# Will this change to a Trainium2 kernel pass its check?

The kernel runs 3 model parts in a row (pythia, phi, minicpm) on the 8 cores of one Trainium2 chip. It is written with Tile and Bass and kept as a source tree under src/, which a build step joins into one file. The check builds it, runs it in the instruction-level simulator with the race detector on, and compares the outputs with a reference. The source before the change passes.

## The change

~~~diff
--- a/src/common/stream.py
+++ b/src/common/stream.py
@@ -1,5 +1,5 @@
 from src.common.order import hold
-RING = 12
+RING = 8
 class Load:
     def __init__(self, tiles, *pieces, row=None):
         self.tiles, self.pieces, self.row = tiles if isinstance(tiles, list) else [tiles], pieces, row
--- a/src/minicpm/loads.py
+++ b/src/minicpm/loads.py
@@ -43,7 +43,6 @@
     k.stream.run("absorbed", loads, after, FLIGHT)
 def load_main(k, after):
     k.stream.run("main", k.wg.loads(k.ins["w_gate"], k.ins["w_up"]), after)
-    k.stream.flush(late=True)
 def _down(k, tiles, first):
     src = k.ins["w_down"][0 : KT_F * P, :].rearrange("(p t) n -> p t n", p=P)
     return [Load(tile_, (tile_[:], src[:, t : t + 1])) for t, tile_ in enumerate(tiles, first)]
@@ -53,6 +52,7 @@
     k.wd = Sliced(WD_CUTS, [*k.wd_late, *k.wd_early])
     rest = Load(k.wdr, (k.wdr[:], k.ins["w_down"][KT_F * P :, :]))
     k.stream.run("w_down", [rest, *_down(k, k.wd_late[:1], 0)], after)
+    k.stream.flush(late=True)
 def load_down_rest(k, after):
     k.stream.run("w_down_rest", _down(k, k.wd_late[1:], 1), after)
 
--- a/src/minicpm/plan.py
+++ b/src/minicpm/plan.py
@@ -14,7 +14,7 @@
 )
 IDLE = dict(
     latents=(0, 1), queries=(4, 2), received=(2, 1), keys_2a=(6, 1), keys_2b=(4, 1),
-    keys_3a=(6, 1), tail=(3, 1), context=(2, 1), before_fetch=(5, 4), mix=(2, 8), x2=(0, 10), activation=(2, 4),
+    keys_3a=(6, 1), tail=(3, 1), context=(2, 1), before_fetch=(5, 4), mix=(2, 8), x2=(0, 8), activation=(2, 4),
     hid=(2, 1), shares=(0, 6),
 )
 def plan():
--- a/src/phi/plan.py
+++ b/src/phi/plan.py
@@ -6,7 +6,7 @@
     live = Lives("phi")
     live.banks(spread=[7], up=[0, 1, 2, 3, 4, 5])
     live.banks(qk=[6, 0], v=[3, 4], turned_heads=[2, 5], scores=[6, 5, 0, 1], probs=[6, 0], values=[1, 6], mix=[0, 1])
-    live.banks(chunk=[7, 2, 5, 3, 4, 0, 1, 0])
+    live.banks(chunk=[7, 2, 5, 3, 4, 0, 1, 0, 0])
     live("pythia.down", "head", columns=[P, 2, KD])
     live("pythia.down", "up", wup=WUP_CUTS.tiles(FL), bout=[P, 2, NL])
     live("pythia.down", "v", bqkv=[P, 3, NL])
--- a/src/phi/weave.py
+++ b/src/phi/weave.py
@@ -75,8 +75,10 @@
     down_first(k, 0, 6, range(3, 5))
     down_first(k, 6, JT - 2)
     down_last(k, JT - 2)
-def out(k, following):
+def out(k, following, prepare):
     k.part.append(k.part_last)
-    down_rest(k, *range(CHUNKS - 1))
+    down_rest(k, 0)
+    prepare()
+    down_rest(k, *range(1, CHUNKS - 1))
     return finish_first(k, following)
 
--- a/src/schedule.py
+++ b/src/schedule.py
@@ -50,8 +50,8 @@
         phi_weave.down(phi, lambda: minicpm_weave.repeat_angles(minicpm))
         settled = phi.exchange.settle()
         stage("phi.out", minicpm_loads.load_absorbed, minicpm, settled)
-        stage("minicpm.head", minicpm_weave.prepare, minicpm)
-        arrived = phi_weave.out(phi, minicpm)
+        prepare = lambda: minicpm_weave.prepare(minicpm)
+        arrived = stage("minicpm.head", phi_weave.out, phi, minicpm, prepare)
         fill = phi_down.last_chunk(phi)
         minicpm_weave.head(minicpm, phi, fill)
         stage("minicpm.query", minicpm_loads.load_down_early, minicpm, arrived)
~~~

## Review

The change shrinks RING from 12 to 8, moves a flush, shifts IDLE x2, adds a chunk bank and moves prepare. What does src/common/stream.py do with RING, flush and late?

~~~text
$ cat -n src/common/stream.py | sed -n '1,80p'
1	from src.common.order import hold
2	RING = 12
3	class Load:
4	    def __init__(self, tiles, *pieces, row=None):
5	        self.tiles, self.pieces, self.row = tiles if isinstance(tiles, list) else [tiles], pieces, row
6	class Stream:
7	    def __init__(self, tc):
8	        self.tc, self.nc, self.turn, self.stores, self.late = tc, tc.nc, 0, [], []
9	        self.sems = [tc.alloc_semaphore(f"bulk{n}") for n in range(RING)]
10	        self.row_sems = [tc.alloc_semaphore(f"rows{n}") for n in range(2)]
11	        self.ranks = {}
12	    def run(self, name, loads, after=None, flight=RING):
13	        sp, done, counts = self.nc.sync, {}, [0] * RING
14	        begun = self.turn
15	        with self.tc.tile_critical(name=name, done=done):
16	            if after is not None:
17	                hold(self.tc, self.tc.active_crit_inst, after, "stream gate")
18	            for load in loads:
19	                n, before = self.turn % RING, (self.turn - flight) % RING
20	                if self.turn - flight >= begun:
21	                    sp.wait_ge(self.sems[before], counts[before])
22	                for out, in_ in load.pieces:
23	                    sp.dma_start(out=out, in_=in_, max_dma_last_dim=load.row).then_inc(self.sems[n], 16)
24	                counts[n] += 16 * len(load.pieces)
25	                done.setdefault((self.sems[n], counts[n]), []).extend(load.tiles)
26	                self.turn += 1
27	        self.flush()
28	    def flush(self, late=False, after=None):
29	        for out, in_ in [*self.stores, *(self.late if late else [])]:
30	            store = self.store_now(self.nc.sync, out, in_)
31	            if after is not None:
32	                hold(self.tc, store.ins, after, "store gate")
33	        self.stores, self.late = [], [] if late else self.late
34	    def piece(self, out, in_, engine=None):
35	        return (engine or self.nc.sync).dma_start(out=out, in_=in_)
36	    def rows(self, name, tiles, pieces):
37	        sem = self.row_sems[0]
38	        self.row_sems.reverse()
39	        with self.tc.tile_critical(name=name, done={(sem, 16 * len(pieces)): tiles}):
40	            for out, in_ in pieces:
41	                self.nc.scalar.dma_start(out=out, in_=in_).then_inc(sem, 16)
42	    def rank(self, engine):
43	        if id(engine) not in self.ranks:
44	            self.ranks[id(engine)] = engine.partition_id()
45	        return self.ranks[id(engine)]
46	    def store(self, out, in_, late=False):
47	        (self.late if late else self.stores).append((out, in_))
48	    def store_now(self, engine, out, in_):
49	        return engine.dma_start(out=out, in_=in_, cond=self.rank(engine) == 0)
~~~

Stream.run takes semaphore n as turn modulo RING, waits on slot (turn - flight) modulo RING for counts[before] when turn - flight is at least begun, and starts counts at zero in each run. Hazard one: a flight above 8 would wait on a newer load's count. What is FLIGHT, and which runs pass it, in src/minicpm/loads.py?

~~~text
$ cat -n src/minicpm/loads.py | sed -n '1,75p'
1	from src.common.base import P
2	from src.common.stream import Load
3	from src.common.transpose import as_row, load_columns
4	from src.common.weights import Sliced, model_slices
5	from src.minicpm.config import BL, C, KT_F, ROW_COS, ROW_GC, ROW_SIN, WD_CUTS, WD_EARLY, WQ_CUTS
6	FLIGHT = 4
7	def load_small(k):
8	    load_columns(k, k.gat, "g_a")
9	    rows = k.rows
10	    k.stream.rows("angles", [rows], [
11	        (rows[:, ROW_COS : ROW_COS + 16], k.ins["cos"][:, :]), (rows[:, ROW_SIN : ROW_SIN + 16], k.ins["sin"][:, :]),
12	        (rows[:, ROW_GC : ROW_GC + C], as_row(k.ins["g_c"])),
13	    ])
14	def load_g_m(k):
15	    load_columns(k, k.gmt, "g_m")
16	def _cut(tile_, out, src, pieces):
17	    n = out.shape[1] // pieces
18	    return [Load(tile_, (out[:, a : a + n], src[:, a : a + n])) for a in range(0, n * pieces, n)]
19	def _latents(k, i):
20	    src = k.ins["lat_past"].rearrange("b (p t) c -> b p (t c)", p=P)[i]
21	    return Load(k.lat[i], (k.lat[i][:].rearrange("p t c -> p (t c)"), src))
22	def _rot(k, pair):
23	    src = k.ins["rot_past"][2 * pair : 2 * pair + 2].rearrange("b (p t) r -> (b p) (t r)", t=32)
24	    return Load(k.rot[pair], (k.rot[pair][:].rearrange("p t r -> p (t r)"), src))
25	def load_front(k):
26	    columns = lambda t, n: t[:, 0 : n * 480].rearrange("p (t n) -> p t n", t=n)
27	    w_q = [
28	        Load(t, (columns(t, b - a), model_slices(k.ins["w_q"], a, b)))
29	        for t, (a, b) in zip(k.wq, WQ_CUTS.cuts)
30	    ]
31	    w_uk = Load(k.wuk, (k.wuk[:], k.ins["w_uk"].rearrange("(p k) h e -> p k (h e)", p=P)))
32	    w_kv = Load(k.wkv, (k.wkv[:], model_slices(k.ins["w_kv"], 0, 20)))
33	    k.stream.run("front", [w_q[0], w_uk, w_kv, *w_q[1:]])
34	def load_cache(k):
35	    k.stream.run("cache", [_rot(k, 0), _latents(k, 0), _latents(k, 1), _rot(k, 1), _latents(k, 2)])
36	def load_absorbed(k, after):
37	    latents = k.ins["lat_past"].rearrange("b (p t) c -> b p (t c)", p=P)[BL - 1]
38	    w_uv = k.ins["w_uv"].rearrange("(p k) h e -> p (k h e)", p=P)
39	    w_o = k.ins["w_o"].rearrange("(j q c) n -> q j (c n)", j=4, c=5)
40	    loads = _cut(k.lat[BL - 1], k.lat[BL - 1][:].rearrange("p t c -> p (t c)"), latents, 4)
41	    loads += _cut(k.wuv, k.wuv[:].rearrange("p k h e -> p (k h e)"), w_uv, 5)
42	    loads += [Load(k.wo, (k.wo[:, j].rearrange("p c n -> p (c n)"), w_o[:, j])) for j in range(4)]
43	    k.stream.run("absorbed", loads, after, FLIGHT)
44	def load_main(k, after):
45	    k.stream.run("main", k.wg.loads(k.ins["w_gate"], k.ins["w_up"]), after)
46	    k.stream.flush(late=True)
47	def _down(k, tiles, first):
48	    src = k.ins["w_down"][0 : KT_F * P, :].rearrange("(p t) n -> p t n", p=P)
49	    return [Load(tile_, (tile_[:], src[:, t : t + 1])) for t, tile_ in enumerate(tiles, first)]
50	def load_down_early(k, after):
51	    k.stream.run("w_down_early", _down(k, k.wd_early, KT_F - WD_EARLY), after)
52	def load_down(k, after):
53	    k.wd = Sliced(WD_CUTS, [*k.wd_late, *k.wd_early])
54	    rest = Load(k.wdr, (k.wdr[:], k.ins["w_down"][KT_F * P :, :]))
55	    k.stream.run("w_down", [rest, *_down(k, k.wd_late[:1], 0)], after)
56	def load_down_rest(k, after):
57	    k.stream.run("w_down_rest", _down(k, k.wd_late[1:], 1), after)
~~~

FLIGHT is 4 in src/minicpm/loads.py line 6 and is passed at line 43; the other runs there take the default RING, so no flight there exceeds 8. Hazard two: semaphores restarted at zero per run may overlap between runs, and what resets them in between is not shown by src/common/stream.py. Which pages of docs/ speak of tile_critical with done?

~~~text
$ grep -rnE 'done=|tile_critical' docs
(library or docs, not printed)
~~~

The diff alters src/phi/weave.py out and the place where prepare is called; its stage stays minicpm.head. What do the lines of src/phi/weave.py do around out, and which arguments do they pass?

~~~text
$ cat -n src/phi/weave.py | sed -n '1,80p'
1	from src.common.base import CHUNKS, P
2	from src.common.heads import JT, NQ, REST, mix_transpose, sum_biases
3	from src.common.partials import chunk_banks
4	from src.common.transpose import copy
5	from src.phi.attention import mix_values, scores, transpose_p, transpose_qk
6	from src.phi.config import NT
7	from src.phi.down import down_first, down_last, down_rest, finish_first, residual
8	from src.phi.loads import load_down, load_qkv, load_wo
9	from src.phi.norm import finish_stats, gains_as_tokens, normalize, spread_stats
10	from src.phi.qkv import angles, finish_qk, finish_v, project_qk, project_v
11	from src.phi.up import finish_up, open_up, project_up, save_up
12	def head(k):
13	    k.qk_acc, k.v_acc, k.s = ([None] * NT for _ in range(3))
14	    gains_as_tokens(k)
15	    finish_stats(k)
16	def up(k, beside):
17	    load_qkv(k)
18	    load_down(k)
19	    open_up(k)
20	    project_up(k, 0, 3)
21	    sum_biases(k)
22	    copy(k, "g", k.bupf[:], k.bup[:])
23	    angles(k)
24	    spread_stats(k)
25	    project_up(k, 3, 18)
26	    for g in range(5):
27	        normalize(k, g)
28	    beside()
29	    project_up(k, 18, 20, by_feature=True)
30	    save_up(k)
31	def qk(k):
32	    k.pool.memset(k.wo[2][REST:, :], 0.0)
33	    load_wo(k)
34	    project_qk(k, 0, 0, 1, 2, 3)
35	    project_qk(k, 1, 0)
36	    project_qk(k, 0, 4)
37	    finish_up(k, 0, 5)
38	    finish_qk(k, 0)
39	    finish_up(k, 5, 7)
40	    project_qk(k, 1, 1, 2)
41	    transpose_qk(k, 0)
42	    project_qk(k, 1, 3)
43	    scores(k, 0)
44	    project_qk(k, 1, 4)
45	def v(k):
46	    k.pool.memset(k.mix[:, :, NQ:], 0.0)
47	    k.pool.memset(k.mixR[REST:, :], 0.0)
48	    k.rest_of = lambda tt: k.mixR[:, tt * P : (tt + 1) * P]
49	    finish_qk(k, 1)
50	    project_v(k, 0, 0, 18)
51	    transpose_qk(k, 1)
52	    project_v(k, 0, 18, 20)
53	    project_v(k, 1, 0, 4)
54	    scores(k, 1)
55	    finish_v(k, 0)
56	    project_v(k, 1, 4, 20)
57	    finish_v(k, 1)
58	def down(k, beside):
59	    k.acc0, k.part = chunk_banks(k, CHUNKS), [k.part_first]
60	    transpose_p(k, 0)
61	    down_first(k, 0, 1, range(3))
62	    transpose_p(k, 1)
63	    down_first(k, 1, 2, range(3))
64	    mix_values(k, 0)
65	    down_first(k, 2, 3, range(3))
66	    mix_values(k, 1)
67	    mix_transpose(k, 0)
68	    finish_up(k, 7, 8)
69	    down_first(k, 3, 4, range(3))
70	    mix_transpose(k, 1)
71	    finish_up(k, 8, 10)
72	    residual(k)
73	    beside()
74	    down_first(k, 4, 6, range(3))
75	    down_first(k, 0, 6, range(3, 5))
76	    down_first(k, 6, JT - 2)
77	    down_last(k, JT - 2)
78	def out(k, following):
79	    k.part.append(k.part_last)
80	    down_rest(k, *range(CHUNKS - 1))
~~~

The banks that the diff alters are set in src/phi/plan.py, where chunk gets a ninth entry. What does the plan say of the chunk banks and of the stages until which each tile lives?

~~~text
$ cat -n src/phi/plan.py | sed -n '1,60p'
1	from src.common.arena import Lives
2	from src.common.base import D, F32, KD, N_CORES, NL, P
3	from src.common.heads import E, FL, HL, JT, NQ
4	from src.phi.config import DOWN_EARLY, GROUP, ROT, T, NT, WQKV_CUTS, WUP_CUTS
5	def plan():
6	    live = Lives("phi")
7	    live.banks(spread=[7], up=[0, 1, 2, 3, 4, 5])
8	    live.banks(qk=[6, 0], v=[3, 4], turned_heads=[2, 5], scores=[6, 5, 0, 1], probs=[6, 0], values=[1, 6], mix=[0, 1])
9	    live.banks(chunk=[7, 2, 5, 3, 4, 0, 1, 0])
10	    live("pythia.down", "head", columns=[P, 2, KD])
11	    live("pythia.down", "up", wup=WUP_CUTS.tiles(FL), bout=[P, 2, NL])
12	    live("pythia.down", "v", bqkv=[P, 3, NL])
13	    live("pythia.down", "qk", xg=[[P, KD, P + 2], [P, KD, P]])
14	    live("pythia.down", "up", F32, gbf=[P, KD, 2])
15	    live("pythia.down", "up", F32, stats=[[P, N_CORES * 6]] * NT)
16	    live("head", "up", F32, mv=[P, NT, 2], s32=[P, 2, NT])
17	    live("up", "qk", F32, scaled=[P, GROUP, T])
18	    live("up", "qk", F32, copies=2, shifts=[P, GROUP, T])
19	    live("head", "up", s16=[[P, 2, NT]] * 2)
20	    live("up", "up", bup=[P, JT])
21	    live("up", "v", wqk=WQKV_CUTS.tiles(NQ, 2))
22	    live("up", "v", hT=[P, KD, T], wv=WQKV_CUTS.tiles(NQ), cos=[P, NT, ROT], sin=[P, NT, ROT])
23	    live("up", "minicpm.query", wdown_first=[[P, D]] * DOWN_EARLY)
24	    live("qk", "minicpm.query", wdown_last=[[P, D]] * (JT - DOWN_EARLY))
25	    live("up", "down", F32, spread=[P, 2, T], saved=[P, JT, NT, P + 2], up_bias=[P, JT], bupf=[P, JT], bsum=[P, NL])
26	    live("up", "v", F32, cos2=[P, NT, 2 * ROT], sin2=[P, NT, 2 * ROT])
27	    live("qk", "v", F32, neg=[P, NT, HL])
28	    live("qk", "v", F32, full=[P, 2, NQ], rot_a=[P, 2, HL, 2 * ROT], rot_b=[P, 2, HL, 2 * ROT])
29	    live("qk", "v", qk=[P, NT, 2 * HL, E], qkT=[E, 2 * HL, T])
30	    live("qk", "down", p=[[P, HL, (tt + 1) * P] for tt in range(NT)])
31	    live("qk", "down", F32, sums=[P, NT, HL])
32	    live("v", "down", mix=[P, NT, 3 * P])
33	    live("qk", "minicpm.query", hid=[P, JT, T], mixR=[P, T])
34	    live("qk", "minicpm.head", recv_first=[P, N_CORES, NL])
35	    live("qk", "minicpm.mix", recv_last=[P, N_CORES, NL])
36	    live("v", "down", v=[P, NT, NQ])
37	    live("qk", "minicpm.query", wo=[[P, D]] * 3)
38	    live("down", "down", pT=[[P, HL, tt + 1, P] for tt in range(NT)])
39	    live("down", "down", F32, rinv=[P, NT, HL])
40	    live("down", "minicpm.query", mixT=[P, 2, T])
41	    live("down", "down", part_first=[P, N_CORES, NL])
42	    live("out", "minicpm.mix", part_last=[P, N_CORES, NL])
43	    live("down", "minicpm.head", F32, rest_first=[P, NL])
44	    live("down", "minicpm.mix", F32, rest_last=[P, NL])
45	    live("out", "minicpm.head", four=[P, 4, NL])
46	    live("out", "minicpm.ffn", y=[[P, NL]] * NT)
47	    live("out", "minicpm.head", F32, two=[P, 2, NL], one=[P, NL])
48	    return live
~~~

The diff places prepare inside out, between the first down_rest and the others. What do prepare and head of src/minicpm/weave.py do, and on which banks?

~~~text
$ cat -n src/minicpm/weave.py | sed -n '1,80p'
1	from src.common.base import BF16, KD, P
2	from src.common.matmul import warm
3	from src.minicpm.attention import (
4	    context, exponentiate, negated_max, new_context, normalize_context, rope_scores, scores, softmax_sums,
5	    spread_reciprocals, weights,
6	)
7	from src.minicpm.consts import constants, late_constants, new_latent_constants, repeat_angles, rope_constants
8	from src.minicpm.ffn import (
9	    apply_g_m, clear_gate_slots, down, gate_up, gated_activation, hid_transposes, load_silu_table, residual,
10	    rms_of_x2, send_out, send_shares, square_x2, sum_of_squares, sum_shares,
11	)
12	from src.minicpm.keys import early_latents, latents, rot_evacuations, rot_transposes
13	from src.minicpm.latent import new_latent, new_latent_columns, new_latent_rows, new_latent_values, new_scores
14	from src.minicpm.loads import load_down, load_down_rest, load_g_m, load_main
15	from src.minicpm.mix import apply_w_o, apply_w_uv, open_w_o, send_mix, send_x2, transpose_mix, transpose_x2
16	from src.minicpm.plan import AT, IDLE
17	from src.minicpm.queries import (
18	    absorb_w_uk, project_new_latent, project_queries, queries_to_sbuf, receive_queries, rms_of_x, rms_to_columns,
19	    send_new_latent, send_queries, transpose_w_uk, transpose_x,
20	)
21	def idle(k, where, **how):
22	    bank, count = IDLE[where]
23	    return warm(k, k.ps[bank][:], count, **how)
24	def banks(k, *numbers):
25	    k.ps |= {n: k.bank("ps", [P, 512]) for n in numbers}
26	    k.ps16 |= {n: k.ps[n][:].bitcast(BF16) for n in numbers}
27	def prepare(k):
28	    banks(k, 2, 3, 4, 5, 6, 7)
29	    constants(k)
30	    k.nc.scalar.preload_act_table_set("natural_log_exp_and_others")
31	    rope_constants(k)
32	    transpose_w_uk(k)
33	    new_latent_constants(k)
34	def head(k, phi, fill):
35	    transpose_x(k)
36	    fill(2)
37	    rms_of_x(k, phi.recv_first[0 : k.x.shape[0]].rearrange("p c n -> p (c n)"))
38	def query(k, fill):
39	    project_queries(k, range(0, 10))
40	    project_new_latent(k)
41	    send_new_latent(k)
42	    project_queries(k, range(10, KD))
43	    rms_to_columns(k)
44	    queries_to_sbuf(k)
45	    fill(2)
46	    k.queries_ready = absorb_w_uk(k)
47	    send_queries(k)
48	    fill(2)
49	    rot_transposes(k, 0)
50	    fill(2)
51	    rot_evacuations(k, 0, "va")
52	    fill()
53	def keys(k):
54	    load_main(k, k.queries_ready)
55	    banks(k, 0, 1)
56	    k.kt = {}
57	    load_g_m(k)
58	    late_constants(k)
59	    early_latents(k, 0)
60	    new_latent_rows(k)
61	    idle(k, "latents")
62	    early_latents(k, 1)
63	    rot_transposes(k, 1)
64	    idle(k, "queries")
65	    new_latent(k)
66	def attention(k):
67	    k.kt[2], k.kt[3] = k.fresh("kt"), k.fresh("kt")
68	    receive_queries(k)
69	    idle(k, "received")
70	    rot_evacuations(k, 1, "aa")
71	    new_latent_values(k)
72	    rope_scores(k, 0, range(4))
73	    scores(k, 0, 0)
74	    scores(k, 0, 1)
75	    new_latent_columns(k)
76	    latents(k, 2, 0, "aa")
77	    idle(k, "keys_2a")
78	    scores(k, 0, 2)
79	    new_scores(k)
80	    scores(k, 0, 3)
~~~

The function down_rest used by out lies in src/phi/down.py, from which src/phi/weave.py imports it. How does that file take chunk banks, and what do down_rest, last_chunk and finish_first do?

~~~text
$ cat -n src/phi/down.py | sed -n '1,80p'
1	from src.common.base import ALU, CHUNKS, P
2	from src.common.exchange import Traffic
3	from src.common.handover import collect, hand_over, landings
4	from src.common.heads import JT, output_products, output_steps
5	from src.common.matmul import Woven
6	from src.common.partials import chunk, chunk_banks, chunk_pipeline, evacuate, in_place, scatter, sum_up
7	from src.common.pipeline import Step, pipeline
8	from src.common.transpose import copy
9	from src.phi.config import NT
10	def traffic(k, following):
11	    k.recv = [k.recv_first, k.recv_last]
12	    slots = ("sum0", "sum1", "x", "out0", "out1")
13	    return Traffic(slots, [*k.recv, *landings(k, range(NT)), following.x])
14	def _hid(k, tt):
15	    return lambda j: k.hid[:, j, tt * P : (tt + 1) * P]
16	def down_first(k, j0, j1, chunks=range(CHUNKS)):
17	    for j in range(j0, j1):
18	        for c in chunks:
19	            k.pe.matmul(k.acc0[c][:], _hid(k, 0)(j), chunk(k.wdown[j][:], c), start=j == 0, stop=False)
20	def down_last(k, j0):
21	    steps = [
22	        Step(
23	            lambda c=c: output_products(k, k.acc0[c][:], 0, c, _hid(k, 0), features=range(j0, JT), first=False),
24	            [(engine, lambda c=c, letter=letter: evacuate(k, letter, k.part[0], c, k.acc0[c]))],
25	        )
26	        for c, (engine, letter) in enumerate(((k.dve, "v"), (k.act, "a")) * CHUNKS) if c < CHUNKS
27	    ]
28	    done = [k.hid, k.mixT, k.mixR, *k.wo, *k.wdown[j0:]]
29	    pipeline(k, "phi_down0", steps, CHUNKS, emptied=[k.part[0], *k.acc0], filled=done)
30	    scatter(k, "sum0", k.recv[0], k.part[0])
31	def down_rest(k, *chunks):
32	    products = lambda n, ps: output_products(k, ps, 1, chunks[n], _hid(k, 1))
33	    parts, done = [(k.part[1], c) for c in chunks], [k.hid, k.mixT, k.mixR, *k.wo, *k.wdown]
34	    chunk_pipeline(k, f"phi_down{chunks[0] + 1}", min(2, len(chunks)), parts, products, filled=done)
35	def last_chunk(k):
36	    c, bank = CHUNKS - 1, chunk_banks(k, 1)[0]
37	    steps = output_steps(k, bank[:], 1, c, _hid(k, 1))
38	    return Woven(lambda step: step(), [(step,) for step in [*steps, lambda: evacuate(k, "a", k.part[1], c, bank)]])
39	def send_rest(k):
40	    scatter(k, "sum1", k.recv[1], k.part[1])
41	    collect(k, 0)
42	def residual(k):
43	    for x, rest in zip(k.xres, (k.rest_first, k.rest_last)):
44	        k.pool.tensor_tensor(out=rest[:], in0=x[:], in1=k.bsum[:], op=ALU.add)
45	def finish_first(k, following):
46	    sum_up(k, 0, k.rest_first[:])
47	    rows = k.y[0][0 : following.x.shape[0], :]
48	    arrival = hand_over(k, "x", following.x, rows)
49	    copy(k, "v", following.xs[:], rows)
50	    return arrival
51	def finish_rest(k):
52	    k.exchange.settle()
53	    sum_up(k, 1, k.rest_last[:], places=in_place(k.recv[1]))
54	    collect(k, 1)
~~~

The docs grep pointed to docs/trainium-docs/programming-models/02-tile.md, lines 118 to 160, where the values listed under done= count from section entry. What does Tile order when two sections share one semaphore?

~~~text
$ cat -n docs/trainium-docs/programming-models/02-tile.md | sed -n '116,166p'
(library or docs, not printed)
~~~

In src/phi/down.py, down_rest calls chunk_pipeline with min(2, number of chunks) banks and last_chunk takes one more. The plan lists nine chunk entries after the change. How do chunk_banks and chunk_pipeline of src/common/partials.py draw on that list?

~~~text
$ cat -n src/common/partials.py | sed -n '1,80p'
1	from src.common.base import ALU, CHUNKS, CW, F32, N_CORES, P
2	from src.common.pipeline import Step, pipeline
3	from src.common.transpose import copy
4	def chunk(w, c):
5	    return w.rearrange("p (r c n) -> p c r n", r=N_CORES, c=CHUNKS)[:, c]
6	def chunk_banks(k, count):
7	    return [k.bank("chunk", [P, N_CORES, CW]) for _ in range(count)]
8	def evacuate(k, engine, part, c, ps):
9	    return copy(k, engine, part[:, :, c * CW : (c + 1) * CW], ps[:])
10	def chunk_pipeline(k, name, depth, chunks, products, **done):
11	    tiles, steps = chunk_banks(k, depth), []
12	    for n, (part, c) in enumerate(chunks):
13	        ps = tiles[n % depth]
14	        frees = [part] * all(part is not other for other, _ in chunks[n + 1 :])
15	        frees += [ps] * (n + depth >= len(chunks))
16	        empty = lambda part=part, c=c, ps=ps: evacuate(k, "a", part, c, ps)
17	        steps.append(Step(lambda n=n, ps=ps: products(n, ps[:]), [(k.act, empty)], frees))
18	    pipeline(k, name, steps, depth, **done)
19	def scatter(k, slot, recv, part):
20	    k.exchange.send(slot, (recv[:], part[:]), rearrange="R p S n -> S p R n")
21	    k.exchange.arrive(slot, recv)
22	def in_place(recv):
23	    pairs = recv[:, 4:8].rearrange("p c n -> p (c n)").bitcast(F32).rearrange("p (c n) -> p c n", c=2)
24	    return recv[:, 0:4], pairs, pairs[:, 0]
25	def sum_up(k, i, *terms, engine=None, places=None):
26	    recv, (four, two, one) = k.recv[i], places or (k.four[:], k.two[:], k.one[:])
27	    add = lambda out, a, b: (engine or k.dve).tensor_tensor(out=out, in0=a, in1=b, op=ALU.add)
28	    k.exchange.arrivals_only(add(four, recv[:, 0:4], recv[:, 4:8]))
29	    add(two, four[:, 0:2], four[:, 2:4])
30	    add(one, two[:, 0], two[:, 1])
31	    for term in terms[:-1]:
32	        add(one, one, term)
33	    add(k.y[i][:], one, terms[-1])
~~~

The diff moves the flush of late stores from load_main to load_down, and send_rest calls collect, which src/phi/down.py imports from src/common/handover.py. Which tiles do the late stores read?

~~~text
$ cat -n src/common/handover.py | sed -n '1,60p'
1	from src.common.base import ALU, BF16, D, KD, N_CORES, NL, P
2	from src.common.matmul import by_hand
3	from src.common.transpose import copy
4	GROUPS_T = 4
5	GROUP_T = KD // GROUPS_T
6	ROWS_T = 2 * P // N_CORES
7	def landings(k, tiles):
8	    new = {i: k.nc.dram_tensor(f"{k.name}_landing{i}", [P, D], BF16)[:, :] for i in tiles}
9	    k.landing = vars(k).get("landing", {}) | new
10	    return [*new.values()]
11	def out_rows(k, i):
12	    return k.out[i * P : (i + 1) * P, :]
13	def hand_over(k, slot, x, y):
14	    k.exchange.send(slot, (x[:].rearrange("p (r f) -> p r f", r=N_CORES), y), repeat="R p f -> S p R f")
15	    return k.exchange.arrive(slot, x)
16	def scale_twice(k, out, y, gain):
17	    split = lambda t: t.rearrange("p (q h t) -> p h q t", h=2, t=KD // 2)
18	    for h in range(2):
19	        a, b = (split(t)[:, h].unsqueeze(2).to_broadcast([P, P // N_CORES, 2, KD // 2]) for t in (y, gain))
20	        k.dve.tensor_tensor(out=out[:, h].rearrange("p (q r t) -> p q r t", r=2, t=KD // 2), in0=a, in1=b, op=ALU.mult)
21	def turn_own(k, out, rows):
22	    banks = [k.bank("owned", [P, n, P]) for n in (4, 1)]
23	    for n in range(GROUP_T):
24	        bank, at = banks[n // 4], n % 4
25	        for g in range(GROUPS_T):
26	            h, t = divmod(GROUP_T * g + n, KD // 2)
27	            columns = rows[:, h, t :: KD // 2]
28	            by_hand(k, bank[ROWS_T * g : ROWS_T * (g + 1), at, :], columns, k.ident[:], start=at == 0)
29	    copy(k, "v", out[:, 0:4, 0:P], banks[0][:])
30	    copy(k, "a", out[:, 4:5, 0:P], banks[1][:])
31	def hand_over_turned(k, slot, x, own):
32	    flat = lambda t: t.rearrange("p n f -> p (n f)")
33	    parts = [
34	        (flat(x[:, GROUP_T * g : GROUP_T * (g + 1)]), flat(own[ROWS_T * g : ROWS_T * (g + 1) : 2]))
35	        for g in range(GROUPS_T)
36	    ]
37	    k.exchange.send(slot, *parts, repeat="R q f -> S (R q) f")
38	    return k.exchange.arrive(slot, x)
39	def collect(k, i):
40	    landing, y = k.landing[i], k.y[i]
41	    quarters = [slice(n, n + P // 4) for n in range(0, P, P // 4)]
42	    k.exchange.to_root(f"out{i}", landing, lambda rank: [
43	        (landing[rows, rank * NL : (rank + 1) * NL], y[rows, :]) for rows in quarters
44	    ])
45	    k.stream.store(out_rows(k, i)[:, 0:NL], y[:], late=True)
46	    k.stream.store(out_rows(k, i)[:, NL:], landing[:, NL:], late=True)
47	def deliver(k, slot, landing, pieces):
48	    k.exchange.to_root(slot, landing, pieces, own=True)
49	    for half, engine in enumerate((k.sp, k.act)):
50	        columns = slice(D // 2 * half, D // 2 * (half + 1))
51	        k.stream.store_now(engine, k.out[:, columns], landing[:, columns])
~~~

The callers of load_main and load_down lie in src/minicpm/weave.py, of which lines 1 to 80 were printed. Where does the rest of that file call load_down and load_down_rest, and what does it do with x2?

~~~text
$ cat -n src/minicpm/weave.py | sed -n '80,159p'
80	    scores(k, 0, 3)
81	    latents(k, 2, 1, "aa")
82	    negated_max(k, 0)
83	    idle(k, "keys_2b")
84	    latents(k, 3, 0, "av")
85	    idle(k, "keys_3a")
86	    latents(k, 3, 1, "av")
87	    exponentiate(k, 0)
88	    rope_scores(k, 1, range(4))
89	    for g in range(4):
90	        scores(k, 1, g)
91	    weights(k, 0, (0, 1), AT.weights[0][0], "aa")
92	    weights(k, 0, (2, 3), AT.weights[0][1], "aa")
93	    negated_max(k, 1)
94	    softmax_sums(k, 0)
95	    exponentiate(k, 1)
96	    for groups in ((0, 1), (2, 3)):
97	        for s in range(2):
98	            context(k, 0, s, groups)
99	    new_context(k, 0)
100	    spread_reciprocals(k, 0)
101	    idle(k, "tail")
102	    weights(k, 1, (0, 1), AT.weights[1][0], "vv")
103	    normalize_context(k, 0)
104	    idle(k, "context")
105	    context(k, 1, 0, (0, 1))
106	    weights(k, 1, (2,), AT.weights[1][1], "va")
107	    context(k, 1, 1, (0, 1))
108	    weights(k, 1, (3,), AT.weights[1][2], "va")
109	    softmax_sums(k, 1)
110	    context(k, 1, 0, (2,))
111	    context(k, 1, 1, (2,))
112	    spread_reciprocals(k, 1)
113	    context(k, 1, 0, (3,))
114	    context(k, 1, 1, (3,))
115	    new_context(k, 1)
116	    normalize_context(k, 1)
117	def mix(k):
118	    apply_w_uv(k)
119	    idle(k, "before_fetch")
120	    send_mix(k)
121	    k.mix_left = k.exchange.cc.last_trigger
122	def mixed(k):
123	    clear_gate_slots(k)
124	    load_silu_table(k)
125	    load_down(k, k.mix_left)
126	    idle(k, "mix")
127	    open_w_o(k)
128	    transpose_mix(k)
129	    apply_w_o(k)
130	    transpose_x2(k)
131	    load_down_rest(k, send_x2(k))
132	def ffn(k):
133	    residual(k)
134	    idle(k, "x2")
135	    square_x2(k)
136	    apply_g_m(k)
137	    sum_of_squares(k)
138	    gate_up(k, (*range(0, 10, 2), *range(1, 10, 2)))
139	    rms_of_x2(k)
140	    gate_up(k, (*range(10, KD, 2), *range(11, KD, 2)))
141	    gated_activation(k)
142	    idle(k, "activation")
143	    hid_transposes(k)
144	    idle(k, "hid")
145	    down(k)
146	    send_shares(k)
147	    idle(k, "shares")
148	    sum_shares(k)
149	    send_out(k)
~~~

Down_rest of chunk 0 takes one chunk bank, the next takes two, and last_chunk one, so nine with the five of down; the late stores read y and landing. For semaphores listed under done=, each section counts afresh, and an increment is held back for the full count of the section before (02-tile.md lines 147 and 157). The plans give lifetimes through Lives, imported from src/common/arena.py, and banks through live.banks. How does that file hand out banks, enter stages and open tiles?

~~~text
$ cat -n src/common/arena.py | sed -n '76,150p'
76	    placed, at = [], {}
77	    for new in blocks:
78	        lowest = 0
79	        for start, end, s in placed:
80	            if s.first <= new.last and new.first <= s.last:
81	                if lowest + new.bytes <= start:
82	                    break
83	                lowest = max(lowest, end)
84	        at[new] = lowest
85	        insort(placed, (lowest, lowest + new.bytes, new), key=lambda p: p[0])
86	    return at
87	class Arena:
88	    def __init__(self, ctx, tc, stages, plans):
89	        self.stages, self.now, self.layers = stages, -1, {}
90	        self.tiles = {name: tiles for plan in plans for name, tiles in plan.tiles.items()}
91	        self.turns = {name: turn for plan in plans for name, turn in plan.turns.items()}
92	        limit = tc.nc.sbuf_bytes_remaining // ALIGN * ALIGN
93	        height = pack([s for specs, _ in self.tiles.values() for s in specs], stages, limit)
94	        assert height <= limit, f"the plan needs {height} of {limit} bytes"
95	        self.sbuf = ctx.enter_context(tc.tile_pool(name="sbuf", bufs=1))
96	        self.psum = ctx.enter_context(tc.tile_pool(name="psum", bufs=1, space=PSUM))
97	    def serve(self, layer, name):
98	        self.layers.setdefault(name, []).append(layer)
99	    def enter(self, stage):
100	        self.now += 1
101	        assert self.stages[self.now] == stage, f"{stage} where {self.stages[self.now]} is due"
102	        for name, (specs, wrap) in self.tiles.items():
103	            plan, attribute = name.split(".")
104	            if specs[0].copies > 1:
105	                continue
106	            if specs[0].last == self.now - 1:
107	                for layer in self.layers[plan]:
108	                    delattr(layer, attribute)
109	            if specs[0].first == self.now:
110	                tile = wrap([self.place(s) for s in specs])
111	                for layer in self.layers[plan]:
112	                    setattr(layer, attribute, tile)
113	    def close(self):
114	        assert self.now == len(self.stages) - 1, f"ends in {self.stages[self.now]}"
115	    def place(self, spec):
116	        assert spec.first <= self.now <= spec.last, f"{spec.name} in {self.stages[self.now]}"
117	        at = spec.at + spec.taken % spec.copies * spec.stride
118	        spec.taken += 1
119	        return self.sbuf.tile(spec.shape, spec.dtype, name=spec.name, offset=at)
120	    def fresh(self, name):
121	        return self.place(self.tiles[name][0][0])
122	    def bank(self, name, shape, dtype):
123	        turn = self.turns[name]
124	        turn.append(turn.pop(0))
125	        return self.psum.tile(shape, dtype, name=f"{name.replace('.', '_')}_b{turn[-1]}", offset=turn[-1] * BANK_BYTES)
~~~

Bank draws rotate, so nine draws use the nine chunk entries. The likely count of CHUNKS is five, from the chunk list. Open points are that number and the collective's internals. Does the changed kernel pass the check?

## Verdict

1. The change cuts RING to 8, flushes late stores after w_down, splits phi down_rest around prepare, adds a chunk bank and warms x2 eight times.
2. Ring: stream.py lines 19 to 25 make a load at default flight wait for the full count of its slot's previous user in that run. FLIGHT 4 waits on a slot not yet reused. For a semaphore listed under done=, 02-tile.md line 157 rebases the body's own waits and holds increments back for the full count of the section before. The new waits concern DMAs already issued on nc.sync, so no cycle was found.
3. Flush: the stores read y and landing (handover.py lines 45 and 46). y lives to minicpm.ffn (phi/plan.py line 46), and out0 is traced in send_rest. The w_down gate, mix_left, comes from send_mix. The collective's internals were not read.
4. Banks: arena.py line 124 rotates the list. With the likely CHUNKS of five, the draws are 5 + 1 + 2 + 1 = 9: the new pipelines take 0, then 1 and 0, and last_chunk takes 0. prepare takes 2 to 7, and phi_down0 lists acc0 as emptied.
5. Stage entries keep their order.
6. x2: bank 0 warming is discarded.
7. The ring weighs most and comes out ordered.

Forecast: passes.

## The check

~~~text
tile_stack_pythia_phi_minicpm_b.py: 49 modules, 2406 lines
Relative error of output 0 in the simulator: 3.986e-03
Relative error of output 1 in the simulator: 5.793e-03
Relative error of output 2 in the simulator: 7.377e-03
1 passed
~~~

## What the pass rests on

The check passed with output errors of 3.986e-03, 5.793e-03 and 7.377e-03, so the answer was right. The pass does not show which wait carries it. Does a default flight of 12 on a ring of eight, which leaves the ninth to twelfth load of a run without a wait, make the check fail?

The default flight in src/common/stream.py line 12 is tied to RING, so the ninth load of a run waits at line 21 until the first load on its semaphore has added its full count. With flight 12 on eight semaphores, loads nine to twelve start without that wait. Increments of two loads in flight can then mix on one bulk semaphore. The run should stop with a semaphore race.

~~~diff
--- a/src/common/stream.py
+++ b/src/common/stream.py
@@ -9,7 +9,7 @@
         self.sems = [tc.alloc_semaphore(f"bulk{n}") for n in range(RING)]
         self.row_sems = [tc.alloc_semaphore(f"rows{n}") for n in range(2)]
         self.ranks = {}
-    def run(self, name, loads, after=None, flight=RING):
+    def run(self, name, loads, after=None, flight=12):
         sp, done, counts = self.nc.sync, {}, [0] * RING
         begun = self.turn
         with self.tc.tile_critical(name=name, done=done):
~~~

The build likely succeeds, and the simulator should then stop with SemaphoreRace on a bulk semaphore, where a wait for the first load's count can be met by increments of the load eight places later.

~~~text
tile_stack_pythia_phi_minicpm_b.py: 49 modules, 2406 lines
E   concourse.bass_interp.WorkerRaceCondition: Worker process crashed during simulation: 1 (exit code 1), 2 (exit code 1), 3 (exit code 1), 4 (exit code 1), 5 (exit code 1), 6 (exit code 1), 7 (exit code 1), 8 (exit code 1)
E   Worker 1 raised bass_rust.SemaphoreRace: SP (I-222) increments semaphore 101:bulk0 from 128 to 144 and is not ordered after DVE (I-14726)'s wait for it >= 128, which can be met by SP (I-210) (incremented it to 64), SP (I-211) (incremented it to 80), SP (I-212) (incremented it to 96), SP (I-213) (incremented it to 112), SP (I-214) (incremented it to 128) and also by SP (I-211) (incremented it to 80), SP (I-212) (incremented it to 96), SP (I-213) (incremented it to 112), SP (I-214) (incremented it to 128) and this update: on hardware the wait may pass after either.
E   (The other workers' errors are in this exception's `raised`, and on stderr.)
1 failed
~~~

## Why

In src/common/stream.py the changed kernel keeps the default flight equal to RING, now 8. In a run at that default, a load eight places after another waits at line 21 for the earlier load's full count before it adds to the same bulk semaphore. With only the default flight set to 12 on eight semaphores, the ninth to twelfth loads of such a run lose that wait, and the check failed: worker 1 raised SemaphoreRace on bulk0, because SP's increment from 128 to 144 was not ordered after DVE's wait for at least 128. The runs do not isolate the moved flush, the ninth chunk entry, the moved prepare or the x2 count. In these runs, a default flight equal to the number of bulk semaphores held at 8, while 12 on eight failed.

Read before the verdict: src/common/stream.py:1-80, src/minicpm/loads.py:1-75, src/phi/weave.py:1-80, src/phi/plan.py:1-60, src/minicpm/weave.py:1-80, src/phi/down.py:1-80, docs/trainium-docs/programming-models/02-tile.md:116-166, src/common/partials.py:1-80, src/common/handover.py:1-60, src/minicpm/weave.py:80-159, src/common/arena.py:76-150.
